# Will this change to a Trainium2 kernel pass its check?

The kernel runs 4 model parts in a row (deberta, fastc, griffin, zamba) on the 8 cores of one Trainium2 chip. It is written with Tile and Bass and kept as a source tree under src/, which a build step joins into one file. The check builds it, runs it in the instruction-level simulator with the race detector on, and compares the outputs with a reference. The source before the change passes.

## The change

~~~diff
--- a/src/common/sems.py
+++ b/src/common/sems.py
@@ -1,5 +1,5 @@
 from types import SimpleNamespace
-COUNTS = {"pe": 7, "act": 5, "dve": 7, "pool": 4}
+COUNTS = {"pe": 7, "act": 5, "dve": 8, "pool": 4}
 NORM = {"tallied": ("dve", 3), "rooted": ("pool", 0), "shifted": ("dve", 4), "centred_d": ("dve", 5), "centred_a": ("act", 3),
         "flipped": ("pe", 5), "fed_d": ("dve", 6), "fed_a": ("act", 4)}
 class Sems:
--- a/src/schedule.py
+++ b/src/schedule.py
@@ -117,46 +117,47 @@
 def zamba(g):
     z, sp = g.zamba, g.nc.sync
     g.nc.gpsimd.memset(z.raw[:, :, 0:3], 0.0)
-    with Exchange(g.tc, [*gr_sends.parts_outs(g, 0), *za_sends.enter_outs(g), *gr_sends.parts_outs(g, 1), gr_sends.y2(g, 0), *de_sends.rows_outs(g)]) as x:
+    outs = [*gr_sends.parts_outs(g, 0), *za_sends.enter_outs(g), *gr_sends.parts_outs(g, 1), gr_sends.y2(g, 0), *de_sends.rows_outs(g), gr_sends.y2(g, 1)]
+    with Exchange(g.tc, outs) as x:
         gr_mlp.wide(g, 0)
         gr_mlp.narrow(g, 0)
         gr_sends.parts(g, x, 0, 0)
         gr_mlp.wide(g, 1, za_load.Join(g, 31, range(0, 2), 1))
-        gr_mlp.narrow(g, 1, za_load.Join(g, 31, range(2, 4), 2))
         gr_mlp.add_up(g, 0)
         za_sends.features(g, x, 1)
         za_enter.squares(g, g.griffin.yt0)
         za_sends.squares(g, x, 2, z.sums)
         gr_mlp.by_rows(g, 0)
+        gr_mlp.narrow(g, 1, za_load.Join(g, 31, range(2, 4), 2))
         tables.fetch(g, ACT.Softplus)
+        za_load.finish_join(g, 31)
+        gr_sends.features(g, x, 0, 4)
         gr_sends.parts(g, x, 1, 3)
-        gr_sends.features(g, x, 0, 4)
         de_sends.rows(g, x, 5)
-    za_load.finish_join(g, 31)
-    za_load.join(g, 29)
-    stream.sent(g, 8.0)
-    za_close.residual(g)
-    stream.feed(g, 32, 33)
-    store(g, 2, slice(0, 256))
-    for i in range(2):
-        store(g, i, slice(0, 768))
-    za_enter.run(g, gr_mlp.Sum(g, 1, 3, 6, 3))
-    za_mix.run(g)
-    with Exchange(g.tc, [*za_sends.outs_outs(g), *za_sends.close_outs(g), gr_sends.y2(g, 1)]) as x:
+        stream.sent(g, 8.0)
+        za_close.residual(g)
+        stream.feed(g, 32, 33)
+        store(g, 2, slice(0, 256))
+        for i in range(2):
+            store(g, i, slice(0, 768))
+        za_enter.run(g, gr_mlp.Sum(g, 1, 3, 6, 3), za_load.Join(g, 29, range(4), 4, 6))
+        za_mix.run(g)
+        gr_mlp.by_rows(g, 1)
+        gr_sends.features(g, x, 1, 6)
+    with Exchange(g.tc, [*za_sends.outs_outs(g), *za_sends.close_outs(g)]) as x:
         za_close.project(g, 0)
         za_sends.outs(g, x, 0, 1)
         za_close.squares(g)
         za_sends.squares(g, x, 0, z.sums2)
         za_close.project(g, 1)
         za_sends.outs(g, x, 1, 2)
-        gr_mlp.by_rows(g, 1)
-        gr_sends.features(g, x, 1, 6)
         za_close.root(g)
         for n in range(3):
             za_close.finish(g, n)
             za_sends.columns(g, x, n, 3 + n)
-    store(g, 2, slice(256, 512))
-    for (q, cols, _), y in zip(za_close.PARTS, z.all_y):
+    for n, ((q, cols, _), y) in enumerate(zip(za_close.PARTS, z.all_y)):
         out = g.outs[3][q * 128 : (q + 1) * 128, :].rearrange("p (r c) -> p r c", r=8)
         sp.dma_start(out=out[:, :, cols], in_=y[:])
+        if n == 0:
+            store(g, 2, slice(256, 512))
 
--- a/src/zamba/enter.py
+++ b/src/zamba/enter.py
@@ -24,7 +24,7 @@
     dve.tensor_scalar(root, root, 1.0 / width, eps, ALU.mult, ALU.add).then_inc(added, 1)
     pool.wait_ge(added, 2)
     pool.tensor_tensor(root, root, g.c.root[:].to_broadcast([128, 2]), ALU.pow).then_inc(rooted, 1)
-def run(g, aside):
+def run(g, aside, join):
     nc, z, arena = g.nc, g.zamba, g.arena
     made, swept, spreads, timed, linked, turned = g.sem.pe[:6]
     curved, softened, faded = g.sem.act[:3]
@@ -48,7 +48,7 @@
         (faded, HEADS): [z.fade[:]],
         (turned, HEADS): [g.c.eye[:]],
         (valued, 2 * HEADS): [z.v[:], z.by[:], *arena.held(4, 5)],
-    } | aside.done()
+    } | aside.done() | join.done()
     with g.tc.tile_critical(name="za_in", done=done):
         clock.keep(g, 7, 8)
         for n in range(3):
@@ -63,7 +63,11 @@
             if n <= BLOCKS:
                 sweep(g, n - 1, swept, scaled, curved)
             if n + 3 <= BLOCKS + HEADS:
+                if n + 3 == BLOCKS + 1:
+                    nc.tensor.wait_ge(join.joined, 4)
                 make(g, n + 3, slots, made, scaled)
+            if 2 <= n <= 5:
+                join.chunk(n - 2)
             if n == 3:
                 steps(g, softened, stepped, timed)
             if n == 4:
--- a/src/zamba/load.py
+++ b/src/zamba/load.py
@@ -55,10 +55,11 @@
         dve.wait_ge(joined, 2)
         dve.tensor_tensor(z.w_dt[:], z.raw_dt[:, 0:K, :], z.raw_dt[:, K:, :], ALU.add).then_inc(joined, 1)
 class Join:
-    def __init__(self, g, n, chunks=range(4), first=0):
+    def __init__(self, g, n, chunks=range(4), on_act=0, on_dve=None):
         self.g, self.n, self.width, self.half = g, n, *((512, n - W_Z) if n < W_U else (U_COLS, n - W_U))
         self.chunks = chunks
-        self.scaled_b, (self.scaled_a, self.joined) = g.sem.act[first], g.sem.dve[first : first + 2]
+        first = on_act if on_dve is None else on_dve
+        self.scaled_b, (self.scaled_a, self.joined) = g.sem.act[on_act], g.sem.dve[first : first + 2]
     def chunk(self, i):
         nc, z, w, k = self.g.nc, self.g.zamba, stream.slot(self.g, self.n), self.chunks[i]
         part = lambda side: w[:, (side * 4 + k) * self.width : (side * 4 + k + 1) * self.width]
~~~

## Review

Nothing has been read yet. The change moves the join of slot 29 into the critical za_in, adds a DVE semaphore, and lets one Exchange enclose za_enter and za_mix. How does src/schedule.py order the stages before the change?

~~~text
$ cat -n src/schedule.py | sed -n '60,139p'
60	    stream.feed(g, 12, 14)
61	    gr_load.run(g)
62	    tables.fetch(g, ACT.Silu)
63	def fastc(g):
64	    fc_half.run(g, 1)
65	    tables.fetch(g, ACT.Exp)
66	    fc_load.late(g)
67	    za_load.run(g)
68	    with Exchange(g.tc, fc_sends.keys_outs(g)) as x:
69	        fc_project.run(g)
70	        fc_sends.keys(g, x)
71	    stream.sent(g, 1.5)
72	    fc_project.wide(g)
73	    fc_attend.run(g)
74	    stream.feed(g, 19, 20)
75	    stream.feed(g, 15, 18)
76	    stream.feed(g, 21, 22)
77	    tables.fetch(g, ACT.Sigmoid)
78	    fc_conv.run(g, gr_load.Aside(g))
79	    stream.feed(g, 23, 24)
80	    fc_half.run(g, 2)
81	    stream.feed(g, 25, 27)
82	def griffin(g):
83	    gr_load.prepare(g)
84	    tables.fetch(g, ACT.Gelu_apprx_tanh)
85	    with Exchange(g.tc, gr_sends.u_outs(g) + fc_sends.rows_outs(g)) as x:
86	        fc_close.run(g)
87	        gr_enter.scale(g)
88	        gr_enter.run(g)
89	        gr_sends.u_pieces(g, x)
90	        gr_enter.split(g)
91	        gr_sends.u_channels(g, x)
92	        fc_sends.rows(g, x, 7)
93	    gr_load.pack(g)
94	    stream.feed(g, 30, 30, 1)
95	    tables.fetch(g, ACT.Exp)
96	    za_load.prepare(g)
97	    gr_rows.residual(g)
98	    with Exchange(g.tc, gr_sends.mix_outs(g)) as x:
99	        gr_recur.run(g)
100	        gr_sends.mix(g, x)
101	    stream.sent(g, 1.0)
102	    stream.feed(g, 28, 28)
103	    za_load.join(g, 30)
104	    with Exchange(g.tc, gr_sends.rows_outs(g)) as x:
105	        gr_rows.run(g)
106	        gr_sends.rows(g, x)
107	    stream.sent(g, 5.0)
108	    tables.fetch(g, ACT.Gelu_apprx_tanh)
109	    stream.feed(g, 31, 31)
110	    stream.feed(g, 29, 29)
111	    za_load.join(g, 28)
112	def store(g, i, rows):
113	    y = g.y_all[i][:, :, :].rearrange("t r d -> t (r d)" if i == 2 else "r p f -> (r p) f")
114	    half = y.shape[1] // 2
115	    for cols in (slice(0, half), slice(half, 2 * half)):
116	        g.nc.sync.dma_start(out=g.outs[i][rows, cols], in_=y[rows, cols])
117	def zamba(g):
118	    z, sp = g.zamba, g.nc.sync
119	    g.nc.gpsimd.memset(z.raw[:, :, 0:3], 0.0)
120	    with Exchange(g.tc, [*gr_sends.parts_outs(g, 0), *za_sends.enter_outs(g), *gr_sends.parts_outs(g, 1), gr_sends.y2(g, 0), *de_sends.rows_outs(g)]) as x:
121	        gr_mlp.wide(g, 0)
122	        gr_mlp.narrow(g, 0)
123	        gr_sends.parts(g, x, 0, 0)
124	        gr_mlp.wide(g, 1, za_load.Join(g, 31, range(0, 2), 1))
125	        gr_mlp.narrow(g, 1, za_load.Join(g, 31, range(2, 4), 2))
126	        gr_mlp.add_up(g, 0)
127	        za_sends.features(g, x, 1)
128	        za_enter.squares(g, g.griffin.yt0)
129	        za_sends.squares(g, x, 2, z.sums)
130	        gr_mlp.by_rows(g, 0)
131	        tables.fetch(g, ACT.Softplus)
132	        gr_sends.parts(g, x, 1, 3)
133	        gr_sends.features(g, x, 0, 4)
134	        de_sends.rows(g, x, 5)
135	    za_load.finish_join(g, 31)
136	    za_load.join(g, 29)
137	    stream.sent(g, 8.0)
138	    za_close.residual(g)
139	    stream.feed(g, 32, 33)
~~~

The stage order is shown: slot 29 is joined by za_load.join before stream.feed(g, 32, 33). The feed now precedes the join. What do Join, join, finish_join and the slots do in src/zamba/load.py?

~~~text
$ cat -n src/zamba/load.py | sed -n '1,80p'
1	import concourse.bass as bass
2	import numpy as np
3	from concourse import mybir
4	from src.common import stream, vectors
5	from src.common.arena import P
6	from src.common.stream import rows
7	from src.zamba.config import BLOCKS, GET, HEADS, K, PUT, TAPS, V
8	from src.zamba.plan import G_A, G_O, NCOLS, TAP, U_COLS, W_U, W_Z
9	ACT, ALU = mybir.ActivationFunctionType, mybir.AluOpType
10	def run(g):
11	    z, pid = g.zamba, g.c.pid
12	    w = lambda n: g.ins["zamba_" + n]
13	    items = [(z.rows[at : at + k, :], w(n)[:].rearrange("(k p) -> k p", p=P)) for at, n, k in ((G_A, "g_a", 2 * K), (G_O, "g_o", HEADS))]
14	    val = w("taps")[:, bass.ds(pid * 512, 512)].rearrange("j (b p) -> b j p", p=P)
15	    items += [(z.rows[TAP + 4 * b : TAP + 4 * b + TAPS, :], val[b]) for b in range(HEADS)]
16	    for e, b in enumerate((PUT, GET)):
17	        items += [(z.rows[TAP + 4 * b : TAP + 4 * b + TAPS, :], w("taps")[:, bass.ds(pid // 4 * P + (V + 256 * e), P)])]
18	    items += [(z.skip[:], w("skip")[:].unsqueeze(0).partition_broadcast(P))]
19	    items += [(z.head[:, i : i + 1], w(n)[:].unsqueeze(1)) for i, n in enumerate(("dt_bias", "a_log"))]
20	    items += [(z.tri[:], g.nc.inline_tensor(np.triu(np.ones((P, P), np.float32)), name="tri_c")[:, :])]
21	    items += [(z.raw_dt[:], rows(w("w_dt"), 0, 2 * K))]
22	    stream.bring(g, "za_small", g.sem.small[3], g.nc.sync, items)
23	def prepare(g):
24	    nc, z = g.nc, g.zamba
25	    dve, act = nc.vector, nc.scalar
26	    turned, raised = g.sem.pe[0], g.sem.act[0]
27	    listed, tapped, rated, joined = g.sem.dve[:4]
28	    cleared = g.sem.pool[0]
29	    done = {
30	        (turned, 1): [z.rows[:], g.c.eye[:]],
31	        (listed, 1): [z.cols[:], *g.arena.held(6)],
32	        (raised, 1): [],
33	        (tapped, BLOCKS * TAPS): [z.taps[:]],
34	        (rated, 3): [z.rate[:], z.head[:], z.sel[:], g.c.eye32[:]],
35	        (joined, 3): [z.raw_dt[:], z.w_dt[:], z.cols[:]],
36	        (cleared, 2): [z.ones[:], z.one[:]],
37	    }
38	    with g.tc.tile_critical(name="za_prepare", done=done):
39	        for t in (z.ones, z.one):
40	            nc.gpsimd.memset(t[:], 1.0).then_inc(cleared, 1)
41	        vectors.turn(g, z.rows, z.cols, NCOLS, 6, (turned, 1), listed)
42	        act.activation(z.rate[:, 1:2], z.head[:, 1:2], ACT.Exp).then_inc(raised, 1)
43	        dve.tensor_copy(z.rate[:, 0:1], z.head[:, 0:1]).then_inc(rated, 1)
44	        dve.tensor_copy(z.sel[:], g.c.eye32[0:HEADS, 0:HEADS].unsqueeze(2).to_broadcast([HEADS, HEADS, P])).then_inc(rated, 1)
45	        dve.wait_ge(raised, 1)
46	        dve.tensor_scalar(z.rate[:, 1:2], z.rate[:, 1:2], -1.0, None, ALU.mult).then_inc(rated, 1)
47	        dve.wait_ge(listed, 1)
48	        for b in range(BLOCKS):
49	            for j in range(TAPS):
50	                at = TAP + 4 * b + j
51	                dve.tensor_scalar(z.taps[:, b, j, :], g.c.eye[:], z.cols[:, at : at + 1], None, ALU.mult).then_inc(tapped, 1)
52	        for i in range(2):
53	            gain = z.cols[:, G_A + i * K : G_A + (i + 1) * K].unsqueeze(2).to_broadcast([P, K, HEADS])
54	            dve.tensor_tensor(z.raw_dt[:, i * K : (i + 1) * K, :], z.raw_dt[:, i * K : (i + 1) * K, :], gain, ALU.mult).then_inc(joined, 1)
55	        dve.wait_ge(joined, 2)
56	        dve.tensor_tensor(z.w_dt[:], z.raw_dt[:, 0:K, :], z.raw_dt[:, K:, :], ALU.add).then_inc(joined, 1)
57	class Join:
58	    def __init__(self, g, n, chunks=range(4), first=0):
59	        self.g, self.n, self.width, self.half = g, n, *((512, n - W_Z) if n < W_U else (U_COLS, n - W_U))
60	        self.chunks = chunks
61	        self.scaled_b, (self.scaled_a, self.joined) = g.sem.act[first], g.sem.dve[first : first + 2]
62	    def chunk(self, i):
63	        nc, z, w, k = self.g.nc, self.g.zamba, stream.slot(self.g, self.n), self.chunks[i]
64	        part = lambda side: w[:, (side * 4 + k) * self.width : (side * 4 + k + 1) * self.width]
65	        gain = lambda side: z.cols[:, G_A + side * K + 4 * self.half + k : G_A + side * K + 4 * self.half + k + 1]
66	        nc.scalar.activation(part(1), part(1), ACT.Copy, scale=gain(1)).then_inc(self.scaled_b, 1)
67	        nc.vector.tensor_scalar(part(0), part(0), gain(0), None, ALU.mult).then_inc(self.scaled_a, 1)
68	        nc.vector.wait_ge(self.scaled_a, i + 1)
69	        nc.vector.wait_ge(self.scaled_b, i + 1)
70	        nc.vector.tensor_tensor(part(0), part(0), part(1), ALU.add).then_inc(self.joined, 1)
71	    def done(self):
72	        count = len(self.chunks)
73	        return {(self.scaled_a, count): [], (self.scaled_b, count): [], (self.joined, count): [stream.slot(self.g, self.n)[:], self.g.zamba.cols[:]]}
74	def join(g, n):
75	    j = Join(g, n)
76	    with g.tc.tile_critical(name=f"za_join{n}", done=j.done()):
77	        for i in range(4):
78	            j.chunk(i)
79	    if n >= W_U:
80	        finish_join(g, n)
~~~

The join adds the scaled parts into the first half of its slot, after waits on counts of its own chunks. How does src/zamba/enter.py place its waits, its chunks and its increments?

~~~text
$ cat -n src/zamba/enter.py | sed -n '1,80p'
1	from concourse import mybir
2	from src.common import clock, stream
3	from src.zamba import links
4	from src.zamba.config import BLOCKS, EPS, GET, HEADS, IN, K, PUT, T, TAPS
5	from src.zamba.plan import U_COLS, W_U, W_Z
6	ACT, ALU, AXIS = mybir.ActivationFunctionType, mybir.AluOpType, mybir.AxisListType
7	ORDER = (PUT, GET, 0, 1, 2, 3)
8	def squares(g, yt):
9	    nc, z, bank = g.nc, g.zamba, g.arena.bank(4)[:, 0:2]
10	    squared, summed, filed = g.sem.act[0], g.sem.pe[0], g.sem.dve[0]
11	    done = {(squared, 1): [yt[:]], (summed, 1): [z.sq[:], z.ones[:]], (filed, 1): [z.sums[:], *g.arena.held(4)]}
12	    with g.tc.tile_critical(name="za_squares", done=done):
13	        nc.scalar.activation(z.sq[:], yt[:], ACT.Square).then_inc(squared, 1)
14	        nc.tensor.wait_ge(squared, 1)
15	        for q in range(2):
16	            last = nc.tensor.matmul(bank[:, q : q + 1], lhsT=z.sq[:, q * 128 : (q + 1) * 128], rhs=z.ones[:, 0:1], start=True, stop=True)
17	        last.then_inc(summed, 1)
18	        nc.vector.wait_ge(summed, 1)
19	        nc.vector.tensor_copy(z.sums[:], bank).then_inc(filed, 1)
20	def root_of(g, sums, root, width, eps, added, rooted):
21	    dve, pool = g.nc.vector, g.nc.gpsimd
22	    dve.tensor_reduce(root, sums.rearrange("p r q -> p q r"), AXIS.X, ALU.add).then_inc(added, 1)
23	    dve.wait_ge(added, 1)
24	    dve.tensor_scalar(root, root, 1.0 / width, eps, ALU.mult, ALU.add).then_inc(added, 1)
25	    pool.wait_ge(added, 2)
26	    pool.tensor_tensor(root, root, g.c.root[:].to_broadcast([128, 2]), ALU.pow).then_inc(rooted, 1)
27	def run(g, aside):
28	    nc, z, arena = g.nc, g.zamba, g.arena
29	    made, swept, spreads, timed, linked, turned = g.sem.pe[:6]
30	    curved, softened, faded = g.sem.act[:3]
31	    added, scaled, stepped, masked, gapped, valued = g.sem.dve[:6]
32	    rooted = g.sem.pool[0]
33	    slots = [stream.slot(g, n) for n in (W_U, W_U + 1, W_Z, W_Z + 1)]
34	    done = {
35	        (made, 1 + BLOCKS + HEADS): [z.h[:], z.w_dt[:], *(s[:] for s in slots)],
36	        (swept, BLOCKS): [z.raw[:], z.taps[:]],
37	        (spreads, 3): [z.ones[:], g.c.ones[:], z.sel[:], z.dt[:]],
38	        (curved, BLOCKS + 1): [z.u[:], z.gate[:]],
39	        (softened, 1): [z.rate[:]],
40	        (added, 5): [z.all_sums[:], z.root[:], z.diag[:]],
41	        (rooted, 1): [g.c.root[:]],
42	        (scaled, 1 + BLOCKS + HEADS): [z.scale[:], z.gate[:], *arena.held(0)],
43	        (timed, 1): [g.c.eye32[:]],
44	        (stepped, 3): [z.step[:], z.one[:]],
45	        (linked, 1): [],
46	        (masked, 3): [z.link[:], z.tri[:], *arena.held(2)],
47	        (gapped, 2 * HEADS): arena.held(6, 7),
48	        (faded, HEADS): [z.fade[:]],
49	        (turned, HEADS): [g.c.eye[:]],
50	        (valued, 2 * HEADS): [z.v[:], z.by[:], *arena.held(4, 5)],
51	    } | aside.done()
52	    with g.tc.tile_critical(name="za_in", done=done):
53	        clock.keep(g, 7, 8)
54	        for n in range(3):
55	            make(g, n, slots, made, scaled)
56	        scales(g, added, rooted, spreads)
57	        make(g, 3, slots, made, scaled)
58	        take(g, 0, made, scaled)
59	        nc.scalar.wait_ge(scaled, 1)
60	        nc.scalar.activation(z.dt[:, 0, :], z.dt[:, 0, :], ACT.Softplus, bias=z.rate[:, 0:1]).then_inc(softened, 1)
61	        for n in range(1, 1 + BLOCKS + HEADS):
62	            take(g, n, made, scaled)
63	            if n <= BLOCKS:
64	                sweep(g, n - 1, swept, scaled, curved)
65	            if n + 3 <= BLOCKS + HEADS:
66	                make(g, n + 3, slots, made, scaled)
67	            if n == 3:
68	                steps(g, softened, stepped, timed)
69	            if n == 4:
70	                links.links(g, curved, linked)
71	            if n == 6:
72	                by_position(g, timed, stepped)
73	                links.spread(g, stepped, spreads)
74	            if n == 7:
75	                links.mask(g, linked, masked)
76	            if n >= 8:
77	                links.gaps(g, n - 8, spreads, gapped)
78	                links.fade(g, n - 8, gapped, faded)
79	            if n >= 9:
80	                links.values(g, n - 9, curved, turned, valued)
~~~

Before the change, Join multiplies both halves of a slot in place on scalar and vector and adds them into the slot; za_in uses DVE 0-5, ACT 0-2, PE 0-5 and pool 0. How do the rest of enter.py and make read the slots?

~~~text
$ cat -n src/zamba/enter.py | sed -n '78,157p'
78	                links.fade(g, n - 8, gapped, faded)
79	            if n >= 9:
80	                links.values(g, n - 9, curved, turned, valued)
81	        nc.tensor.wait_ge(masked, 3)
82	        aside.add()
83	        links.gaps(g, HEADS - 1, spreads, gapped)
84	        links.fade(g, HEADS - 1, gapped, faded)
85	        for h in range(HEADS):
86	            links.weigh_values(g, h, turned, valued)
87	            if h >= 2:
88	                continue
89	            links.values(g, h + 2, curved, turned, valued)
90	        nc.scalar.wait_ge(scaled, 1 + BLOCKS + HEADS)
91	        nc.scalar.activation(z.gate[:], z.gate[:], ACT.Silu).then_inc(curved, 1)
92	        aside.file()
93	def bank_of(g, n):
94	    return g.arena.bank((n - 1) % 3)[:, 0:T] if n else g.arena.bank(3)[0:HEADS, 0:T]
95	def make(g, n, slots, made, scaled):
96	    pe, z = g.nc.tensor, g.zamba
97	    if n >= 4:
98	        pe.wait_ge(scaled, n - 2)
99	    for k in range(K):
100	        if n == 0:
101	            w = z.w_dt[:, k, :]
102	        elif n <= BLOCKS:
103	            at = k % 4 * U_COLS + ORDER[n - 1] * 128
104	            w = slots[k // 4][:, at : at + 128]
105	        else:
106	            at = k % 4 * 512 + (n - 1 - BLOCKS) * 128
107	            w = slots[2 + k // 4][:, at : at + 128]
108	        last = pe.matmul(bank_of(g, n), lhsT=w, rhs=z.h[:, k, :], start=k == 0, stop=k == K - 1)
109	    last.then_inc(made, 1)
110	def take(g, n, made, scaled):
111	    dve, z = g.nc.vector, g.zamba
112	    scale = z.scale[:] if n else z.scale[0:HEADS, :]
113	    if n == 0:
114	        out = z.dt[:, 0, :]
115	    elif n <= BLOCKS:
116	        out = z.raw[:, ORDER[n - 1], 3:]
117	    else:
118	        out = z.gate[:, n - 1 - BLOCKS, :]
119	    dve.wait_ge(made, n + 1)
120	    dve.tensor_tensor(out, bank_of(g, n), scale, ALU.mult).then_inc(scaled, 1)
121	def scales(g, added, rooted, spreads):
122	    nc, z, bank = g.nc, g.zamba, g.arena.bank(6)[:, 0:T]
123	    root_of(g, z.all_sums[:], z.root[:], IN, EPS, added, rooted)
124	    nc.vector.wait_ge(rooted, 1)
125	    for q in range(2):
126	        nc.vector.tensor_scalar(z.diag[:, q, :], g.c.eye32[:], z.root[:, q : q + 1], None, ALU.mult).then_inc(added, 1)
127	    nc.tensor.wait_ge(added, 4)
128	    for q in range(2):
129	        last = nc.tensor.matmul(bank[:, q * 128 : (q + 1) * 128], lhsT=z.ones[:], rhs=z.diag[:, q, :], start=True, stop=True)
130	    last.then_inc(spreads, 1)
131	    nc.vector.wait_ge(spreads, 1)
132	    nc.vector.tensor_copy(z.scale[:], bank).then_inc(added, 1)
133	    nc.vector.wait_ge(added, 5)
134	def sweep(g, n, swept, scaled, curved):
135	    nc, z, b = g.nc, g.zamba, ORDER[n]
136	    out = g.arena.bank(4 + n % 2)[:, 0:T]
137	    nc.tensor.wait_ge(scaled, n + 2)
138	    if n >= 2:
139	        nc.tensor.wait_ge(curved, n - 1)
140	    for j in range(TAPS):
141	        last = nc.tensor.matmul(out, lhsT=z.taps[:, b, j, :], rhs=z.raw[:, b, j : j + T], start=j == 0, stop=j == TAPS - 1)
142	    last.then_inc(swept, 1)
143	    nc.scalar.wait_ge(swept, n + 1)
144	    nc.scalar.activation(z.u[:, b, :], out, ACT.Silu).then_inc(curved, 1)
145	def steps(g, softened, stepped, timed):
146	    nc, z, bank = g.nc, g.zamba, g.arena.bank(7)
147	    nc.vector.wait_ge(softened, 1)
148	    nc.vector.tensor_scalar(z.step[:], z.dt[:, 0, :], z.rate[:, 1:2], None, ALU.mult).then_inc(stepped, 1)
149	    nc.vector.wait_ge(stepped, 1)
150	    nc.vector.tensor_tensor_scan(z.dt[:, 1, :], z.one[:], z.step[:], 0.0, ALU.mult, ALU.add).then_inc(stepped, 1)
151	    nc.tensor.wait_ge(stepped, 2)
152	    for i in range(2):
153	        for q in range(2):
154	            at = (i * 2 + q) * HEADS
155	            last = nc.tensor.transpose(bank[:, at : at + HEADS], z.dt[:, i, q * 128 : (q + 1) * 128], g.c.eye32[0:HEADS, 0:HEADS])
156	    last.then_inc(timed, 1)
157	def by_position(g, timed, stepped):
~~~

The four slots in za_in come from stream.slot, and Join takes its slot the same way. How does src/common/stream.py map a number to a slot and release it for feeds 32 and 33?

~~~text
$ cat -n src/common/stream.py | sed -n '1,80p'
1	from types import SimpleNamespace
2	from src.common.arena import BF16, P, WEIGHTS, recut
3	UNIT = 2048
4	TURNS = 8
5	PLACES = (
6	    (0, 2, ()), (2, 3, ()), (5, 3, ()), (8, 3, ()), (11, 3, ()), (14, 3, ()),
7	    (17, 3, ()), (20, 3, ()), (23, 2, ()), (25, 2, ()), (0, 2, (0,)), (2, 2, (1,)),
8	    (4, 3, (1, 2)), (7, 3, (2, 3)), (10, 1, (3,)), (11, 2, (4,)), (13, 2, (4, 5)), (15, 2, (5,)),
9	    (17, 2, (6,)), (19, 3, (6, 7)), (22, 3, (7, 8)), (0, 3, (10, 11)), (3, 3, (11, 12)), (25, 2, (9,)),
10	    (6, 3, (12, 13)), (9, 3, (13, 14, 15)), (12, 3, (15, 16)), (15, 2, (17,)), (17, 2, (18,)), (19, 2, (19,)),
11	    (21, 4, (19, 20)), (0, 4, (21, 22)), (4, 2, (22,)), (25, 2, (23,)),
12	)
13	def ring(nc, tc, arena):
14	    put = lambda n, first, units: arena.put(f"load{n}", [P, units * UNIT], BF16, WEIGHTS[0] + first * UNIT * 2)
15	    return SimpleNamespace(
16	        slots=[put(n, first, units) for n, (first, units, _) in enumerate(PLACES)],
17	        landed=[tc.alloc_semaphore(f"landed{i}") for i in range(TURNS)],
18	        freed=[tc.alloc_semaphore(f"freed{i}") for i in range(TURNS)],
19	        calm=tc.alloc_semaphore("calm"),
20	    )
21	def slot(g, n):
22	    return g.ring.slots[n]
23	def feed(g, first, last, calm=0):
24	    for n in range(first, last + 1):
25	        load(g, n, g.loads[n], calm)
26	def free(g, n, reader):
27	    reader.then_inc(g.ring.freed[n % TURNS], 1)
28	def sent(g, us):
29	    sp, issued = g.nc.sync, g.sem.pool[3]
30	    with g.tc.tile_critical(name="sent", done={(issued, 1): []}):
31	        g.nc.gpsimd.nop().then_inc(issued, 1)
32	        sp.wait_ge(issued, 1)
33	        sp.nop(cycle_cnt=int(us * 1200))
34	def arrived(g, first):
35	    first.then_inc(g.ring.calm, 1)
36	def load(g, n, pieces, calm):
37	    sp, tensor = g.nc.sync, slot(g, n)
38	    landed = g.ring.landed[n % TURNS]
39	    with g.tc.tile_critical(name=f"load{n}", done={(landed, 16 * len(pieces)): [tensor[:]]}):
40	        if calm:
41	            sp.wait_ge(g.ring.calm, calm)
42	        for m in PLACES[n][2]:
43	            sp.wait_ge(g.ring.freed[m % TURNS], m // TURNS + 1)
44	        for first, view, *rest in pieces:
45	            lane, step = rest or (0, view.shape[-1])
46	            out = tensor[lane : lane + view.shape[0], first : first + 1]
47	            runs = [[step, view.shape[1]]] if len(view.shape) == 3 else []
48	            sp.dma_start(out=recut(out, [out.ap[0], *runs, [1, view.shape[-1]]]), in_=view).then_inc(landed, 16)
49	def rows(w, lo, hi):
50	    return w[lo * P : hi * P, :].rearrange("(k p) n -> p k n", p=P)
51	def cols(w, at, n):
52	    return w[:, at : at + n].rearrange("(k p) n -> p k n", p=P)
53	def rows_inner(w):
54	    return w[:, :].rearrange("(p k) n -> p k n", p=P)
55	def bring(g, name, sem, queue, items):
56	    done = {(sem, 16 * len(items)): list({out.tensor.name: g.arena.whole(out) for out, _ in items}.values())}
57	    with g.tc.tile_critical(name=name, done=done):
58	        for out, view in items:
59	            queue.dma_start(out=out, in_=view).then_inc(sem, 16)
~~~

In za_in the new wait for joined 4 stands at n = 4, but chunk 3 is issued at n = 5, behind the scalar wait for swept 5 of sweep(g, 4), if BLOCKS is 6. Which values do BLOCKS and HEADS have?

~~~text
$ cat -n src/zamba/config.py | sed -n '1,11p'
1	T, D, V, HEADS = 256, 2048, 4096, 4
2	IN = D // 2
3	K = IN // 128
4	BLOCKS = HEADS + 2
5	PUT, GET = HEADS, HEADS + 1
6	TAPS = 4
7	EPS = 1e-5
8	COLS = D // 8
9	def spec(every, pair):
10	    return {"zamba_w_z": (None, every), "zamba_w_dt": (None, every), "zamba_w_o": (every, None), "zamba_g_o": (every,),
11	            "zamba_dt_bias": (every,), "zamba_a_log": (every,), "zamba_skip": (every,)}
~~~

Slots 29, 32 and 33 lie at units 19, 4 and 25, so the earlier feed touches other units than 29. Which semaphores does Sum(g, 1, 3, 6, 3) take, and can it meet DVE 6 and 7 or ACT 4?

~~~text
$ cat -n src/griffin/mlp.py | sed -n '1,80p'
1	from concourse import mybir
2	from src.common import clock, stream
3	from src.common.arena import BF16
4	from src.griffin.config import D, HALF, KD, KF, OWN, ROW_PIECES
5	from src.griffin.plan import W_DOWN, W_MLP
6	ACT, ALU = mybir.ActivationFunctionType, mybir.AluOpType
7	def wide(g, h, aside=None):
8	    nc, r, arena = g.nc, g.griffin, g.arena
9	    made, bent, met = g.sem.pe[0], g.sem.act[0], g.sem.dve[0]
10	    w, hid = stream.slot(g, W_MLP), (r.hid0, r.hid1)[h]
11	    done = {
12	        (made, 2 * KF): [*(t[:] for t in r.normed), w[:], *([g.c.ones[:], *arena.held(6)] if h == 0 else [])],
13	        (bent, KF): [],
14	        (met, KF): [hid[:], r.act[:], *arena.held(0, 2), *(arena.held(4, 5) if h == 0 else [])],
15	    } | (aside.done() if aside else {})
16	    with g.tc.tile_critical(name=f"gr_wide{h}", done=done):
17	        if h == 0:
18	            clock.keep(g, 6, 7)
19	            for piece in range(len(ROW_PIECES)):
20	                for f in range(KF):
21	                    widen(g, h, f, [piece], made)
22	        for f in range(KF):
23	            if h:
24	                if f >= 2:
25	                    nc.tensor.wait_ge(met, f - 1)
26	                widen(g, h, f, range(len(ROW_PIECES)), made)
27	            nc.scalar.wait_ge(made, 2 * f + 1)
28	            if f >= 2:
29	                nc.scalar.wait_ge(met, f - 1)
30	            nc.scalar.activation(r.act[:, f % 2, :], sum_of(g, h, f, 0), ACT.Gelu_apprx_tanh).then_inc(bent, 1)
31	            nc.vector.wait_ge(made, 2 * f + 2)
32	            nc.vector.wait_ge(bent, f + 1)
33	            nc.vector.tensor_tensor(hid[:, f, :], r.act[:, f % 2, :], sum_of(g, h, f, 1), ALU.mult).then_inc(met, 1)
34	            if aside and f:
35	                aside.chunk(f - 1)
36	def sum_of(g, h, f, i):
37	    return g.arena.bank((f if h == 0 else f % 2) * 2 + i)[:, 0:HALF]
38	def narrow(g, h, aside=None):
39	    nc, r, arena = g.nc, g.griffin, g.arena
40	    summed, moved, kept = g.sem.pe[1], g.sem.act[1], g.sem.dve[1]
41	    w, hid, part = stream.slot(g, W_DOWN), *((r.hid0, r.part0), (r.hid1, r.part1))[h]
42	    done = {
43	        (summed, KD): [hid[:], w[:]],
44	        (moved, KD // 2): [part[:], *arena.held(4, 6)],
45	        (kept, KD // 2): [part[:], *arena.held(5, 7)],
46	    } | (aside.done() if aside else {})
47	    with g.tc.tile_critical(name=f"gr_narrow{h}", done=done):
48	        for j in range(KD):
49	            out = arena.bank(4 + j % 4)[:, 0:HALF]
50	            engine, copy, sem = (nc.vector, nc.vector.tensor_copy, kept) if j % 2 else (nc.scalar, nc.scalar.copy, moved)
51	            if j >= 4:
52	                nc.tensor.wait_ge(sem, (j - 4) // 2 + 1)
53	            for f in range(KF):
54	                last = nc.tensor.matmul(out, lhsT=w[:, f * D + j * 128 : f * D + j * 128 + 128], rhs=hid[:, f, :], start=f == 0, stop=f == KF - 1)
55	            last.then_inc(summed, 1)
56	            engine.wait_ge(summed, j + 1)
57	            copy(part[:, j, :], out).then_inc(sem, 1)
58	        for i in range(len(aside.chunks) if aside else 0):
59	            aside.chunk(i)
60	def widen(g, h, f, pieces, made):
61	    pe, r, w = g.nc.tensor, g.griffin, stream.slot(g, W_MLP)
62	    for i in range(2):
63	        for piece in pieces:
64	            for k in ROW_PIECES[piece]:
65	                at, place = (i * KD + k) * 384 + f * 128, (k - ROW_PIECES[piece][0]) * OWN
66	                rows = r.normed[piece][:, 4 * h : 4 * h + 4, place : place + OWN]
67	                last = pe.matmul(sum_of(g, h, f, i), lhsT=w[:, at : at + 128], rhs=rows, start=k == 0, stop=k == KD - 1)
68	        if pieces[-1] == len(ROW_PIECES) - 1:
69	            last.then_inc(made, 1)
70	class Sum:
71	    def __init__(self, g, h, bank=0, on_pe=0, on_act=0):
72	        r = g.griffin
73	        self.g, self.h, self.bank, self.summed, self.filed = g, h, bank, g.sem.pe[on_pe], g.sem.act[on_act]
74	        self.parts, self.yt = ((r.parts0, r.yt0), (r.parts1, r.yt1))[h]
75	        self.total = g.arena.bank(bank)[:, 0:HALF]
76	    def add(self):
77	        pe, eye = self.g.nc.tensor, self.g.c.eye[:]
78	        pe.matmul(self.total, lhsT=eye, rhs=self.g.griffin.xts[:, 4 * self.h : 4 * self.h + 4, :], start=True, stop=False)
79	        for c in range(8):
80	            last = pe.matmul(self.total, lhsT=eye, rhs=self.parts[:, c, :], start=False, stop=c == 7)
~~~

BLOCKS is 6 and HEADS 4, so the new wait is at n = 4 and the chunk 3 at n = 5; Sum takes PE 6 and ACT 3, clear of ACT 4. Which slots does W_Z and W_U name, and how many columns has U_COLS?

~~~text
$ grep -rnE 'W_Z|W_U|U_COLS =' src
src/griffin/recur.py:5:from src.griffin.plan import W_U
src/griffin/recur.py:48:                    stream.free(g, W_U + k, last)
src/griffin/plan.py:8:W_U, W_Y, W_GATE, W_O, W_MLP, W_DOWN = 19, 21, 23, 24, 26, 27
src/griffin/plan.py:78:    for first, n in ((W_U, "u"), (W_Y, "y")):
src/griffin/enter.py:7:from src.griffin.plan import G_A, W_U, W_Y
src/griffin/enter.py:51:    w = [stream.slot(g, n + h) for n in (W_U, W_Y) for h in range(2)]
src/griffin/load.py:5:from src.griffin.plan import B_I, B_R, G_A, G_M, NCOLS, RATE, RATE0, TAIL_COLS, W_GATE, W_U
src/griffin/load.py:53:        self.w = [stream.slot(g, W_U + half) for half in range(2)]
src/deberta/plan.py:9:W_QKV, W_O, W_UP, W_DOWN = 0, 1, 2, 5
src/deberta/plan.py:54:        out[W_UP + i] = [(at, cols(w("up"), 1024 * i + at, run), 0, 1024) for at in range(0, 1024, run)]
src/deberta/ffn.py:6:from src.deberta.plan import B_DOWN, B_UP, W_DOWN, W_UP
src/deberta/ffn.py:29:        ffn.rise(g, d.x1t, None, up, d.cols[:, B_UP : B_UP + FC], ACT.Gelu_apprx_tanh, d.hid, (4, 5, 6, 7), {8: W_UP, 16: W_UP + 1}, grouped, lit)
src/deberta/ffn.py:32:        ffn.fall(g, d.hid, outs, down, False, {0: W_UP + 2, 8: W_DOWN, 16: W_DOWN + 1, 23: W_DOWN + 2}, lit, True)
src/deberta/load.py:6:from src.deberta.plan import B_A, B_DOWN, B_O, B_UP, G_A, W_DOWN, W_O, W_QKV, W_UP, WIDE
src/deberta/load.py:38:    stream.feed(g, W_O, W_UP + 2)
src/deberta/load.py:46:    d.w_up, d.w_down = ([stream.slot(g, n + i) for i in range(3)] for n in (W_UP, W_DOWN))
src/zamba/plan.py:6:U_COLS = 1024
src/zamba/plan.py:8:W_Z, W_U, W_O = 28, 30, 32
src/zamba/plan.py:69:        out[W_Z + h] = [(i * 4 * 512, rows(w("z"), i * K + 4 * h, i * K + 4 * h + 4)) for i in range(2)]
src/zamba/plan.py:70:        out[W_U + h] = []
src/zamba/plan.py:74:            out[W_U + h] += [(first, part[:, :, bass.ds(pid * 512, 512)], 0, U_COLS), (first + 512, part[:, :, V:], 0, U_COLS)]
src/zamba/enter.py:5:from src.zamba.plan import U_COLS, W_U, W_Z
src/zamba/enter.py:33:    slots = [stream.slot(g, n) for n in (W_U, W_U + 1, W_Z, W_Z + 1)]
src/zamba/load.py:8:from src.zamba.plan import G_A, G_O, NCOLS, TAP, U_COLS, W_U, W_Z
src/zamba/load.py:59:        self.g, self.n, self.width, self.half = g, n, *((512, n - W_Z) if n < W_U else (U_COLS, n - W_U))
src/zamba/load.py:79:    if n >= W_U:
~~~

The Exchange outs of the change come from sends files. Which output and index do the griffin sends use, including y2(g, 1)?

~~~text
$ cat -n src/griffin/sends.py | sed -n '1,37p'
1	from src.griffin.config import MAIN, Q, TAIL_AT
2	BLOCK = slice(0, MAIN)
3	def channels(g):
4	    r = g.griffin
5	    return [r.u_own[BLOCK, :, :], r.tail_u[TAIL_AT, :, :], r.side_own[BLOCK, :, :], r.tail_side[TAIL_AT, :, :]]
6	def u_outs(g):
7	    return [*(t[:] for t in g.griffin.us), *channels(g)]
8	def u_pieces(g, x):
9	    for piece, u in enumerate(g.griffin.uc):
10	        x.gather(piece, u[:].rearrange("p k t -> p (k t)"), "R p f -> S p R f")
11	def u_channels(g, x):
12	    r = g.griffin
13	    for n, src in enumerate((r.u_block, r.u_tail, r.side_block, r.side_tail)):
14	        out = channels(g)[n].rearrange_multi_partition("(q k) r t -> q k r t", q=Q)
15	        x.scatter(3 + n, src[:].rearrange_multi_partition("(s q) k t -> s q k t", s=8), "R S q k t -> S q k R t", out)
16	def mix_outs(g):
17	    return [g.griffin.mixr[:], g.griffin.tail_mixr[:]]
18	def mix(g, x):
19	    r = g.griffin
20	    for i, (src, out) in enumerate(((r.mix[BLOCK, :], r.mixr), (r.tail_mix[TAIL_AT, :], r.tail_mixr))):
21	        view = out[:].rearrange_multi_partition("(r q) k a -> r q k a", r=8)
22	        x.scatter(i, src.rearrange_multi_partition("(q k) (s a) -> q k s a", q=Q, s=8), "R q k S a -> S R q k a", view)
23	def rows_outs(g):
24	    return [*(t[:] for t in g.griffin.normed), g.griffin.xts[:]]
25	def rows(g, x):
26	    r = g.griffin
27	    for piece, t in enumerate(r.ht):
28	        x.gather(piece, t[:].rearrange("p k t -> p (k t)"), "R p f -> S p R f")
29	    x.scatter(len(r.ht), r.xt[:], "R p S a -> S p R a")
30	def parts_outs(g, h):
31	    return [(g.griffin.parts0, g.griffin.parts1)[h][:]]
32	def parts(g, x, h, i):
33	    x.scatter(i, (g.griffin.part0, g.griffin.part1)[h][:], "R p S t -> S p R t")
34	def y2(g, h):
35	    return g.y_all[2][:, :, :].rearrange("(h q p) r d -> h p q r d", h=2, p=128)[h]
36	def features(g, x, h, i):
37	    x.gather(i, (g.griffin.y0, g.griffin.y1)[h][:], "R p q d -> S p q R d")
~~~

Which indices do the zamba sends use, and do they agree with the six and then seven outputs?

~~~text
$ cat -n src/zamba/sends.py | sed -n '1,14p'
1	def enter_outs(g):
2	    return [g.zamba.h[:], g.zamba.all_sums[:]]
3	def features(g, x, i):
4	    x.gather(i, g.griffin.yt0[:], "R p t -> S p R t")
5	def squares(g, x, i, sums):
6	    x.gather(i, sums[:], "R p q -> S p R q")
7	def outs_outs(g):
8	    return [g.zamba.all_sums2[:], g.zamba.outs0[:], g.zamba.outs1[:]]
9	def outs(g, x, q, i):
10	    x.scatter(i, (g.zamba.out0, g.zamba.out1)[q][:], "R p S c -> S p R c")
11	def close_outs(g):
12	    return [t[:] for t in g.zamba.all_y]
13	def columns(g, x, n, i):
14	    x.gather(i, g.zamba.y[n][:], "R p c -> S p R c")
~~~

All seven outputs of the first Exchange and six of the second agree with their indices. What do the docs say on tile_critical and the order of its instructions?

~~~text
$ grep -rnE 'tile_critical|collective\(|shared_outs|out of semaphores|[0-9]+ semaphores' docs
(library or docs, not printed)
~~~

The docs grep pointed to docs/trainium-docs/programming-models/02-tile.md lines 118 to 140. Do engines run a critical body in traced order there, with its own waits alone?

~~~text
$ cat -n docs/trainium-docs/programming-models/02-tile.md | sed -n '78,157p'
(library or docs, not printed)
~~~

The docs page calls the body of a critical section raw Bass, between whose instructions Tile adds no waits. The cycle found in za_in remains. Does the check of the changed kernel end in a deadlock, as lines 61 to 66 of src/zamba/enter.py with the added wait and chunks imply?

## Verdict

1. The change moves the four chunks of Join(29) into za_in and makes PE wait for joined 4 before make(7). Before, join(g, 29) was its own section, and Tile ordered make(7) behind its listed count.
2. BLOCKS is 6 (config.py line 4), so n + 3 == BLOCKS + 1 holds at n = 4. There PE waits for joined 4. Chunks 0 to 3 are issued at n = 2 to 5, so chunk 3 follows in n = 5.
3. In n = 5, sweep(g, 4) comes before chunk 3 (enter.py line 64). Its matmuls increment swept on PE behind the n = 4 wait. ACT then waits for swept 5 (line 143).
4. Chunk 3 puts its ACT scaling behind that wait. DVE waits for scaled_b 4 (load.py line 69) before joined 4. The cycle is PE joined 4, DVE scaled_b 4, ACT swept 5, PE sweep(4). Nothing in the printed body breaks it.
5. Semaphores: Join takes ACT 4 and DVE 6 and 7; za_in takes ACT 0-2 and DVE 0-5; Sum takes PE 6 and ACT 3. These are disjoint.
6. Memory: slots 29, 32 and 33 start at units 19, 4 and 25 with two units each, so the early feed leaves 29 alone.
7. Exchange: seven outputs match indices 0 to 6, six match 0 to 5. The placement of y_all and the entry barrier's order against the stores were not read and stay open, with less weight than the cycle.

Forecast: deadlock.

## The check

~~~text
tile_stack_deberta_fastc_griffin_zamba.py: 48 modules, 2627 lines
E   concourse.bass_interp.DeadlockException: Deadlock detected!
Core 4 deadlocked waiting for Sem114 (dve1), sem=125 is_ge 131 in I-6988
Core 4 deadlocked waiting for Sem120 (dve7), sem=3 is_ge 4 in I-3904
Core 4 deadlocked waiting for Sem162 (DMAHOSTGEN0_88), sem=128 is_ge 160 in I-7085
Core 4 deadlocked waiting for Sem102 (pe1), sem=71 is_ge 72 in I-3930
Core 4 deadlocked waiting for Sem112 (act4), sem=17 is_ge 18 in I-3944
(cores stuck: [0, 1, 2, 3, 4, 5, 6, 7]; every core's waits and its program are in check.log)
1 failed
~~~

## Finding the cause

The run deadlocked: DVE 7 stands at 3 of 4, PE 1 at 71 of 72, ACT 4 at 17 of 18. Which engines do the instructions I-3904, I-3930 and I-3944 belong to in check.log?

~~~text
$ grep -rnE 'Core 4 .*(dve7|pe1\)|act4)|I-3904|I-3930|I-3944|I-6988' check.log
17: Core 4 deadlocked waiting for Sem114 (dve1), sem=125 is_ge 131 in instruction I-6988
18: Core 4 deadlocked waiting for Sem120 (dve7), sem=3 is_ge 4 in instruction I-3904
20: Core 4 deadlocked waiting for Sem102 (pe1), sem=71 is_ge 72 in instruction I-3930
21: Core 4 deadlocked waiting for Sem112 (act4), sem=17 is_ge 18 in instruction I-3944
221: I-3940: ACT Activation no_sync_deps=[I-3930] out=[dt.bfloat16@timed_kernel/load29_123_set+3584:[[4096, 128], [1, 512]]] in=[dt.bfloat16@timed_kernel/load29_123_set+3584:[[4096, 128], [1, 512]], 0, dt.float32@timed_kernel/za_cols_253_set+15:[[44, 128], [1, 1]], 0] func=ActivationFunctionType.Copy  update:S[act4]++1
224: I-3946: DVE TensorTensor no_sync_deps=[I-3944] wait:S[pe0]>=77 out=[dt.bfloat16@timed_kernel/za_raw_294_set+780:[[1554, 128], [1, 256]]] in=[dt.float32@pair1_set:[[1024, 128], [1, 256]], dt.float32@timed_kernel/za_scale_264_set:[[256, 128], [1, 256]]] op=AluOpType.mult  update:S[dve1]++1 layer=timed_kernel
335: I-4090:  PL TensorTensor no_sync_deps=[I-6988] wait:S[act0]>=88 out=[dt.float32@timed_kernel/za_m_278_set:[[512, 128], [1, 256]]] in=[dt.float32@timed_kernel/za_m_278_set:[[512, 128], [1, 256]], dt.bfloat16@timed_kernel/za_gate_296_set:[[1024, 128], [1, 256]]] op=AluOpType.mult  update:S[pool0]++1 layer=timed_kern
718: Core 5 deadlocked waiting for Sem114 (dve1), sem=125 is_ge 131 in instruction I-6988
719: Core 5 deadlocked waiting for Sem120 (dve7), sem=3 is_ge 4 in instruction I-3904
721: Core 5 deadlocked waiting for Sem102 (pe1), sem=71 is_ge 72 in instruction I-3930
722: Core 5 deadlocked waiting for Sem112 (act4), sem=17 is_ge 18 in instruction I-3944
922: I-3940: ACT Activation no_sync_deps=[I-3930] out=[dt.bfloat16@timed_kernel/load29_123_set+3584:[[4096, 128], [1, 512]]] in=[dt.bfloat16@timed_kernel/load29_123_set+3584:[[4096, 128], [1, 512]], 0, dt.float32@timed_kernel/za_cols_253_set+15:[[44, 128], [1, 1]], 0] func=ActivationFunctionType.Copy  update:S[act4]++1
925: I-3946: DVE TensorTensor no_sync_deps=[I-3944] wait:S[pe0]>=77 out=[dt.bfloat16@timed_kernel/za_raw_294_set+780:[[1554, 128], [1, 256]]] in=[dt.float32@pair1_set:[[1024, 128], [1, 256]], dt.float32@timed_kernel/za_scale_264_set:[[256, 128], [1, 256]]] op=AluOpType.mult  update:S[dve1]++1 layer=timed_kernel
932: Core 7 deadlocked waiting for Sem114 (dve1), sem=125 is_ge 131 in instruction I-6988
933: Core 7 deadlocked waiting for Sem120 (dve7), sem=3 is_ge 4 in instruction I-3904
935: Core 7 deadlocked waiting for Sem102 (pe1), sem=71 is_ge 72 in instruction I-3930
936: Core 7 deadlocked waiting for Sem112 (act4), sem=17 is_ge 18 in instruction I-3944
1130: Core 0 deadlocked waiting for Sem114 (dve1), sem=125 is_ge 131 in instruction I-6988
1131: Core 0 deadlocked waiting for Sem120 (dve7), sem=3 is_ge 4 in instruction I-3904
1133: Core 0 deadlocked waiting for Sem102 (pe1), sem=71 is_ge 72 in instruction I-3930
1134: Core 0 deadlocked waiting for Sem112 (act4), sem=17 is_ge 18 in instruction I-3944
[cut]
~~~

The log shows I-3940, the scaling of load29 on ACT, ordered after I-3930, and I-3946 on DVE ordered after I-3944. With the code and the awaited semaphores, I-3904 is the added wait on PE, I-3930 the Silu on ACT and I-3944 the DVE sum of load29. The patch issues chunk 3 one turn sooner, ahead of the ACT wait. Does this let the three engines pass the cycle?

The cycle lies in za_in. PE stands at I-3904, the wait for joined 4 (dve7 at 3 of 4) that the change adds before make(7) at n = 4. ACT stands at I-3930, the Silu of sweep(g, 4), which waits for swept (pe1 at 71 of 72); PE issues that sweep in n = 5, behind I-3904. DVE stands at I-3944, the sum of chunk 3 of slot 29, waiting for scaled_b (act4 at 17 of 18). Its ACT scaling, I-3940, follows I-3930. The line that set it off is the guard "if 2 <= n <= 5", with join.chunk(n - 2): it issues the fourth chunk in n = 5, after the sweep that needs PE, while PE already asks for all four chunks at n = 4.

~~~diff
--- a/src/zamba/enter.py
+++ b/src/zamba/enter.py
@@ -66,8 +66,8 @@
                 if n + 3 == BLOCKS + 1:
                     nc.tensor.wait_ge(join.joined, 4)
                 make(g, n + 3, slots, made, scaled)
-            if 2 <= n <= 5:
-                join.chunk(n - 2)
+            if 1 <= n <= 4:
+                join.chunk(n - 1)
             if n == 3:
                 steps(g, softened, stepped, timed)
             if n == 4:
~~~

The check likely passes. Chunk 3 then follows sweep(g, 3) on ACT, whose PE matmuls precede the wait for joined 4, and take(4) on DVE, which needs make(4) from n = 1. The four chunks can finish with PE parked at that wait, and the join stays overlapped with za_in.

~~~text
tile_stack_deberta_fastc_griffin_zamba.py: 48 modules, 2627 lines
Relative error of output 0 in the simulator: 3.128e-03
Relative error of output 1 in the simulator: 4.646e-03
Relative error of output 2 in the simulator: 7.547e-03
Relative error of output 3 in the simulator: 8.779e-03
1 passed
~~~

## Why

In src/zamba/enter.py the change made PE wait at n = 4 for joined (dve7) to reach 4, while the fourth chunk of slot 29 was issued in n = 5. Its ACT scaling followed the Silu of sweep(g, 4), which waited for swept (pe1) from matmuls that PE issued after its own wait. DVE needed that scaling (act4) before its fourth increment of joined. The run deadlocked with dve7 at 3 of 4, pe1 at 71 of 72 and act4 at 17 of 18; issuing each chunk one turn sooner, with no other edit, passed.

The order hung with the fourth chunk's scaling behind the Silu of sweep(g, 4) and PE awaiting all four chunks before that sweep; before the change and in the version that passed, all four chunks were written ahead of it.

Read before the verdict: src/schedule.py:60-139, src/zamba/load.py:1-80, src/zamba/enter.py:1-80, src/zamba/enter.py:78-157, src/common/stream.py:1-80, src/zamba/config.py:1-11, src/griffin/mlp.py:1-80, src/griffin/sends.py:1-37, src/zamba/sends.py:1-14, docs/trainium-docs/programming-models/02-tile.md:78-157.
